# Will this change to a Trainium2 kernel pass its check?

The kernel runs 3 model parts in a row (gemma, jetmoe, whisper) on the 8 cores of one Trainium2 chip. It is written with Tile and Bass and kept as a source tree under src/, which a build step joins into one file. The check builds it, runs it in the instruction-level simulator with the race detector on, and compares the outputs with a reference. The source before the change passes.

## The change

~~~diff
--- a/src/common/plan.py
+++ b/src/common/plan.py
@@ -43,11 +43,11 @@
     spans = [_at(_GEMMA, name, offset + 8192 * i, 8192) for name, offset, count in places for i in range(count)]
     return {f"slot{i}": span for i, span in enumerate(spans)}
 _JETMOE = {
-    **_slots(("mixT", 0, 3), ("w0", 0, 3), ("w1", 0, 1), ("wr", 0, 1), ("wd", 0, 3)),
+    "shared": _at(_GEMMA, "mixT", 0, 16896),
+    **_slots(("mixT", 16896, 1), ("w0", 0, 3), ("w1", 0, 1), ("work", 0, 2), ("wr", 0, 1), ("wd", 0, 3)),
     "xT": _at(_GEMMA, "w1", 8192, 16384),
-    "xrest": _at(_GEMMA, "mixT", 24576, 2048),
-    "shared": _at(_GEMMA, "work", 0, 16896),
-    "early": _at(_GEMMA, "work", 16896, 5504),
+    "xrest": _at(_GEMMA, "mixT", 25088, 2048),
+    "early": _at(_GEMMA, "work", 16384, 5504),
     "gates": _GEMMA["gates"],
     "route": _at(_GEMMA, "h2", 13824, 4512),
     "zeros": _at(_GEMMA, "wr", 8192, 1024),
@@ -62,7 +62,7 @@
     "junk": _at(_GEMMA, "hid", 0, 4096),
     "late_junk": _at(_GEMMA, "h2", 13824, 4096),
     "hs": _at(_GEMMA, "part0", 2048, 1408),
-    "send": _at(_GEMMA, "work", 0, 8192),
+    "send": _at(_GEMMA, "mixT", 0, 8192),
     "dense_a": _at(_GEMMA, "hid", 0, 11264),
     "dense_b": _at(_GEMMA, "rows", 0, 11264),
     "dense_w": _GEMMA["h2"],
@@ -70,16 +70,18 @@
 _WHISPER = {
     "x": _at(_GEMMA, "mine", 3584, 2560),
     "load1": _at(_JETMOE, "sg", 0, 18432),
-    "load2": _JETMOE["hs_all"],
-    "load3": _at(_JETMOE, "shared", 8192, 8704),
+    "load4": _at(_JETMOE, "hs", 0, 2560),
     "keep": _GEMMA["keep"],
     "temp": _at(_GEMMA, "mine", 0, 3584),
-    "w_mid": _at(_JETMOE, "slot0", 0, 17408),
-    "small": _at(_JETMOE, "slot0", 17408, 8192),
-    "w_up": _at(_JETMOE, "slot3", 0, 18432),
-    "land2": _at(_JETMOE, "slot3", 18432, 6144),
-    "w_down": _at(_JETMOE, "slot6", 0, 15872),
-    "land": _at(_JETMOE, "slot6", 15872, 8704),
+    "load2": _JETMOE["hs_all"],
+    "load3": _at(_JETMOE, "shared", 8192, 6400),
+    "w_mid": _at(_JETMOE, "shared", 14592, 13056),
+    "small": _at(_JETMOE, "slot5", 0, 8192),
+    "mem": _at(_JETMOE, "slot5", 8192, 5120),
+    "w_up": _at(_JETMOE, "slot1", 0, 18432),
+    "land2": _at(_JETMOE, "slot1", 18432, 6144),
+    "w_down": _at(_JETMOE, "slot4", 0, 15872),
+    "land": _at(_JETMOE, "slot4", 15872, 8704),
     "memT": _at(_JETMOE, "slot8", 0, 15360),
     "kv": _at(_JETMOE, "slot8", 15360, 8448),
     "kv_in": _at(_JETMOE, "slot7", 0, 6912),
--- a/src/jetmoe/order.py
+++ b/src/jetmoe/order.py
@@ -10,7 +10,8 @@
 from src.jetmoe.loads import keep_own_rows, load_own_gates, load_ring, load_shared, weight_pieces
 from src.jetmoe.overflow import dense, load_flag, overflow_counts, overflow_flag, overflow_limits
 from src.jetmoe.plan import (
-    add_slots, last_bank, open_exchange, place_early, place_experts, place_ring, place_routed, place_send, place_start,
+    add_slots, last_bank, open_exchange, place_early, place_experts, place_ring, place_routed, place_send, place_shared,
+    place_start,
 )
 from src.jetmoe.route import (
     count_routed, load_slots_in_use, load_window_starts, make_tables, number_slots, owner_totals, pick_mine,
@@ -18,7 +19,9 @@
 )
 from src.jetmoe.routed import Pipeline, gate_section, up_section
 from src.jetmoe.shared import shared_activate, shared_gather, shared_products, shared_rows_exchange
-def begin_ring(k):
+def begin_loads(k):
+    place_shared(k)
+    load_shared(k)
     k.pieces, k.fed = weight_pieces(k.ins), 0
     place_ring(k)
 def feed(k, end, after=None):
@@ -27,7 +30,6 @@
     k.fed = end
 def first_part(k):
     place_early(k)
-    load_shared(k)
     load_own_gates(k)
     rest = by_core(k, PE, k.nc.tensor, {"rest_at": lambda r: MAIN if r < N_CORES - 1 else 0})
     k.rest_at = rest["rest_at"]
--- a/src/jetmoe/plan.py
+++ b/src/jetmoe/plan.py
@@ -14,10 +14,11 @@
 def place_x(k):
     k.x_main = k.map.tile("xT", "x_main", [P, TB, N_CORES, 2, P])
     k.x_rest = k.map.tile("xrest", "x_rest", [P, TB, 2, P])
+def place_shared(k):
+    k.ws = k.map.tile("shared", "ws", [P, 2, ND, FSL])
+    k.wsd = k.map.tile("shared", "wsd", [P, FSJ, DSL])
 def place_early(k):
     m: Space = k.map
-    k.ws = m.tile("shared", "ws", [P, 2, ND, FSL])
-    k.wsd = m.tile("shared", "wsd", [P, FSJ, DSL])
     k.gates_own = m.tile("early", "gates_own", [OWN, E])
     k.lower = m.tile("early", "lower", [P, P])
     k.iota1 = m.tile("early", "iota1", [P, CAP], F32)
--- a/src/schedule.py
+++ b/src/schedule.py
@@ -11,7 +11,7 @@
 from src.jetmoe.dispatch import input_columns
 from src.jetmoe.loads import load_gates
 from src.jetmoe.order import (
-    begin_ring, begin_start, end, fall_back, feed, finish_batch, first_part, fourth_part, last_tile, projections, rows,
+    begin_loads, begin_start, end, fall_back, feed, finish_batch, first_part, fourth_part, last_tile, projections, rows,
     registers, scale_tile, second_part, share_tile, start_rows, take_tile, third_part,
 )
 from src.jetmoe.plan import place_gates, place_x as place_x_jetmoe
@@ -26,11 +26,11 @@
     place_gates(j)
     load_gates(j)
     first_units(g)
-    begin_ring(j)
-    feed(j, 6)
+    begin_loads(j)
+    feed(j, 4)
     other_units(g, 1)
     g.map.free("w1")
-    feed(j, 7)
+    feed(j, 5)
     other_units(g, 2)
 def gemma_to_jetmoe(g, j):
     place_x_jetmoe(j)
--- a/src/whisper/loads.py
+++ b/src/whisper/loads.py
@@ -3,10 +3,9 @@
 def vectors(k):
     first = [(k.rowsA[n : n + 1], s) for n, s in enumerate(("g_a", "b_a"))]
     first += [(k.b_qkv[:, n], "b_" + s) for n, s in enumerate("qkv")] + [(k.b_ck[:], "b_ck")]
+    first += [(k.rowsO[n : n + 1], s) for n, s in enumerate(("b_o", "b_co", "b_down"))] + [(k.b_cq[:], "b_cq")]
     norms = [(k.rowsB[n : n + 1], s) for n, s in enumerate(("g_c", "b_c", "g_m", "b_m"))]
-    rest = [(k.rowsO[n : n + 1], s) for n, s in enumerate(("b_o", "b_co", "b_down"))]
-    rest += [(k.b_cv[:], "b_cv"), (k.b_cq[:], "b_cq")]
-    groups = (([k.rowsA, k.b_qkv, k.b_ck], first), ([k.rowsB], norms), ([k.rowsO, k.b_cv, k.b_cq], rest))
+    groups = (([k.rowsA, k.b_qkv, k.b_ck, k.rowsO, k.b_cq], first), ([k.rowsB, k.b_cv], norms + [(k.b_cv[:], "b_cv")]))
     return [Load(tiles, [(dst, as_row(k.ins[s])) for dst, s in rows]) for tiles, rows in groups]
 def halves(tiles, src):
     return [whole(tile, src[:, 5 * n : 5 * n + 5]) for n, tile in enumerate(tiles)]
@@ -14,7 +13,7 @@
     return whole(k.mem[f], by_tile(k.ins["mem"])[:, f])
 def load_first(k):
     w_qkv = [whole(w, by_partition(k.ins["w_" + s])) for w, s in zip(k.w_qkv, "qkv")]
-    k.stream.section("whisper_first", [*vectors(k), *w_qkv])
+    k.stream.section("whisper_first", [vectors(k)[0], *w_qkv])
 def load_second(k, after):
     wo = k.ins["w_o"][:, :].rearrange("(i r) c -> r i c", r=320)
     mid = k.ins["w_o"][:, :].rearrange("(i r) c -> i r c", r=320)[:, 128:192].rearrange("i (s q) c -> i s (q c)", q=2)
@@ -22,7 +21,8 @@
     middle = Load([k.w_oC], [(k.w_oC[:].rearrange("p q c -> p (q c)"), mid)])
     up_bias = Load([k.b_up], [(k.b_up[:], as_row(k.ins["b_up"]))])
     keys = [mem(k, 0), *halves(k.w_ck, by_partition(k.ins["w_ck"])), mem(k, 1), mem(k, 2)]
-    k.stream.section("whisper_second", [*keys, full, middle, mem(k, 3), up_bias], after=after, window=(3, 3))
+    loads = [*keys, vectors(k)[1], full, middle, mem(k, 3), up_bias]
+    k.stream.section("whisper_second", loads, after=after, window=(3, 3))
 def middle_loads(k):
     w_cq = whole(k.w_cq, by_partition(k.ins["w_cq"]))
     groups = [mem(k, 4), w_cq, mem(k, 5)], halves(k.w_cv, by_partition(k.ins["w_cv"]))
--- a/src/whisper/plan.py
+++ b/src/whisper/plan.py
@@ -13,10 +13,10 @@
     k.rowsO = m.tile("load1", "rowsO", [3, CW])
     k.b_cq = m.tile("load1", "b_cq", [1, CW])
     k.mem = [m.tile("load2", f"mem{f}", [P, D]) for f in range(4)]
-    k.b_cv = m.tile("load2", "b_cv", [1, 320])
+    k.b_cv = m.tile("load3", "b_cv", [1, 320])
     k.w_oO = m.tile("load3", "w_oO", [P, N_CORES, CW])
     k.w_oC = m.tile("load3", "w_oC", [P, 2, CW])
-    k.rowsA = m.tile("load3", "rowsA", [2, D])
+    k.rowsA = m.tile("load4", "rowsA", [2, D])
     k.rowsB = m.tile("load3", "rowsB", [4, D])
     k.b_qkvb = m.tile("keep", "b_qkvb", [T, 3, CW])
     k.lnA = m.tile("keep", "lnA", [P, NK, 2], F32)
@@ -36,7 +36,7 @@
     k.v = m.tile("temp", "v", [T, CW])
 def place_middle(k):
     m = k.map
-    k.mem += [m.tile("w_mid", f"mem{f}", [P, D]) for f in (4, 5)]
+    k.mem += [m.tile("mem", f"mem{f}", [P, D]) for f in (4, 5)]
     k.w_cq = m.tile("w_mid", "w_cq", [P, NK, CW])
     k.w_cv = [m.tile("w_mid", f"w_cv{n}", [P, 5, 320]) for n in range(2)]
     k.w_coO = m.tile("w_mid", "w_coO", [P, N_CORES, CW])
~~~

## Review

The diff moves the jetmoe spans shared, send, slots and xrest among the gemma spans mixT and work in src/common/plan.py. The question for this read is where those gemma spans lie, how long each is, and which jetmoe spans share bytes under the map.

~~~text
$ cat -n src/common/plan.py | sed -n '1,80p'
1	SBUF_BYTES = 212_832
2	BANK_BYTES = 2048
3	N_BANKS = 8
4	def _stack(base, sizes):
5	    spans = {}
6	    for name, size in sizes.items():
7	        spans[name] = (base, size)
8	        base += size
9	    return spans
10	def _end(spans, name):
11	    return sum(spans[name])
12	_GEMMA = _stack(
13	    0,
14	    {
15	        "x": 18432,
16	        "xT": 18432,
17	        "wqkv": 18432,
18	        "mixT": 18432,
19	        "wo": 9216,
20	        "h2": 18432,
21	        "wr": 9216,
22	        "w0": 24576,
23	        "w1": 24576,
24	        "w2": 24576,
25	        "work": 22400,
26	        "keep": 4288,
27	        "gates": 256,
28	    },
29	)
30	_ALL = {"const": (_end(_GEMMA, "gates"), 1568)}
31	def _at(spans, name, offset, size):
32	    return (spans[name][0] + offset, size)
33	_GEMMA |= {
34	    "wd": (0, 41472),
35	    "hid": (41472, 9216),
36	    "part0": (50688, 4608),
37	    "parts": _at(_GEMMA, "h2", 0, 9216),
38	    "part1": _at(_GEMMA, "h2", 9216, 4608),
39	    "rows": _at(_GEMMA, "w2", 0, 18432),
40	    "mine": _at(_GEMMA, "w2", 18432, 4736),
41	}
42	def _slots(*places):
43	    spans = [_at(_GEMMA, name, offset + 8192 * i, 8192) for name, offset, count in places for i in range(count)]
44	    return {f"slot{i}": span for i, span in enumerate(spans)}
45	_JETMOE = {
46	    **_slots(("mixT", 0, 3), ("w0", 0, 3), ("w1", 0, 1), ("wr", 0, 1), ("wd", 0, 3)),
47	    "xT": _at(_GEMMA, "w1", 8192, 16384),
48	    "xrest": _at(_GEMMA, "mixT", 24576, 2048),
49	    "shared": _at(_GEMMA, "work", 0, 16896),
50	    "early": _at(_GEMMA, "work", 16896, 5504),
51	    "gates": _GEMMA["gates"],
52	    "route": _at(_GEMMA, "h2", 13824, 4512),
53	    "zeros": _at(_GEMMA, "wr", 8192, 1024),
54	    "routed": _at(_GEMMA, "w1", 8192, 16384),
55	    "rows": (24576, 16256),
56	    "hs_all": _at(_GEMMA, "hid", 0, 11264),
57	    "arrive": _at(_GEMMA, "h2", 0, 8192),
58	    "near": _at(_GEMMA, "h2", 8192, 10240),
59	    "sg": _at(_GEMMA, "rows", 0, 14784),
60	    "keep": _at(_GEMMA, "wd", 16384, 2048),
61	    "temp": _at(_GEMMA, "wd", 18432, 3584),
62	    "junk": _at(_GEMMA, "hid", 0, 4096),
63	    "late_junk": _at(_GEMMA, "h2", 13824, 4096),
64	    "hs": _at(_GEMMA, "part0", 2048, 1408),
65	    "send": _at(_GEMMA, "work", 0, 8192),
66	    "dense_a": _at(_GEMMA, "hid", 0, 11264),
67	    "dense_b": _at(_GEMMA, "rows", 0, 11264),
68	    "dense_w": _GEMMA["h2"],
69	}
70	_WHISPER = {
71	    "x": _at(_GEMMA, "mine", 3584, 2560),
72	    "load1": _at(_JETMOE, "sg", 0, 18432),
73	    "load2": _JETMOE["hs_all"],
74	    "load3": _at(_JETMOE, "shared", 8192, 8704),
75	    "keep": _GEMMA["keep"],
76	    "temp": _at(_GEMMA, "mine", 0, 3584),
77	    "w_mid": _at(_JETMOE, "slot0", 0, 17408),
78	    "small": _at(_JETMOE, "slot0", 17408, 8192),
79	    "w_up": _at(_JETMOE, "slot3", 0, 18432),
80	    "land2": _at(_JETMOE, "slot3", 18432, 6144),
~~~

Those lines gave the placement: mixT begins at 55296 (18432+18432+18432), new shared covers 55296 to 72192, slot0 ends at 80384, and slot5 and slot6 cover 184320 to 200704 in work. Hazard named: ring slots in work may meet live gemma tiles. The question for schedule.py, changed by the diff, is what is freed before each feed.

~~~text
$ cat -n src/schedule.py | sed -n '18,97p'
18	from src.whisper.config import D as D_WHISPER
19	from src.whisper.loads import load_first
20	from src.whisper.order import (
21	    before_x, cross_half, first_norm, first_residual, mlp_half as whisper_mlp, queries, self_attention,
22	)
23	from src.whisper.plan import open_exchange, place_first, place_late, place_middle, place_small, place_x
24	def gemma(g, j):
25	    attention_half(g)
26	    place_gates(j)
27	    load_gates(j)
28	    first_units(g)
29	    begin_ring(j)
30	    feed(j, 6)
31	    other_units(g, 1)
32	    g.map.free("w1")
33	    feed(j, 7)
34	    other_units(g, 2)
35	def gemma_to_jetmoe(g, j):
36	    place_x_jetmoe(j)
37	    place_output(g, j.x_main, j.x_rest)
38	    j.x = in_place(g.out_all, D_JETMOE)
39	    def hand_on(t):
40	        input_columns(j, g.ex_out, t, g.x1[:, t, :])
41	    first_part(j)
42	    feed(j, 8)
43	    down_tile(g, 0, hand_on)
44	    down_tile(g, 1, hand_on)
45	    second_part(j)
46	    down_tile(g, 2, hand_on)
47	    third_part(j)
48	    down_tile(g, 3, hand_on, lambda: fourth_part(j))
49	    g.map.free("wd", "hid")
50	    g.ex_out.release(g.part[0])
51	    g.map.free("part0")
52	    begin_start(j)
53	    take_tile(j, 0)
54	    registers(j)
55	    scale_tile(j, 0)
56	    share_tile(j, 0)
57	    output_columns(g, 2)
58	    take_tile(j, 1)
59	    hand_on(2)
60	    scale_tile(j, 1)
61	    sum_parts(g, 3)
62	    share_tile(j, 1, lambda: share(g, 3, "z"))
63	    take_tile(j, 2)
64	    output_columns(g, 3)
65	    scale_tile(j, 2)
66	    share_tile(j, 2, lambda: hand_on(3))
67	    feed(j, 10, g.ex_out.last_send)
68	    last_tile(j)
69	    for t in range(NT):
70	        store_gemma(g, t)
71	    end_gemma(g)
72	def jetmoe(g, j, w):
73	    g.map.free("rows")
74	    fall_back(j)
75	    j.map.free("keep", "temp")
76	    feed(j, len(j.pieces) - LATE)
77	    place_x(w)
78	    projections(j, w.x_landing)
79	def jetmoe_to_whisper(j, w):
80	    def hand_on(k, i):
81	        cols = batch_columns(i)
82	        n = min(cols.stop, D_WHISPER) - cols.start
83	        if n > 0:
84	            to_everyone(k.ex, w.x_landing, slice(cols.start, cols.start + n), k.near[i][0:OWN:TB, 0, 0:n])
85	    start_rows(j)
86	    place_first(w)
87	    load_first(w)
88	    feed(j, len(j.pieces))
89	    rows(j)
90	    place_middle(w)
91	    w.warm = Warm(w, j.warm.zeros)
92	    before_x(w)
93	    for i in range(len(BATCHES)):
94	        finish_batch(j, i, hand_on)
95	    end(j)
96	def whisper(j, w):
97	    open_exchange(w)
~~~

The schedule showed begin_ring after first_units, feed to 6 and 7 around the free of w1, and feed to 8 after first_part. Which gemma tiles are placed on mixT, wo, w0, work and h2, and where are they freed? Gemma's plan, the sibling of src/jetmoe/plan.py in the diff, likely tells.

~~~text
$ cat -n src/gemma/plan.py | sed -n '24,98p'
24	    k.mixT = [m.tile("mixT", f"mixT{t}", [P, N_CORES, 2, P]) for t in range(NT)]
25	    k.cs = m.tile("w1", "cs", [P, 3, T])
26	    k.rot = m.tile("w1", "rot", [P, 2, NT, P])
27	    k.k_mine = [m.tile("w2", f"k_mine{u}", [P, 256]) for u in range(2)]
28	    k.v_mine = [m.tile("w2", f"v_mine{u}", [P, 2, P]) for u in range(2)]
29	    k.k_raw = [m.tile("w1", f"k_raw{u}", [P, 2, 256]) for u in range(2)]
30	    k.kT = [m.tile("w1", f"kT{u}", [P, 2, 256]) for u in range(2)]
31	    k.v = [m.tile("w1", f"v{u}", [P, 2, 2, P]) for u in range(2)]
32	    k.tmp_k = [m.tile("w1", f"tmp_k{i}", [P, 2, 256]) for i in range(2)]
33	    k.tmp_q = [m.tile("w1", f"tmp_q{i}", [P, 2, P]) for i in range(2)]
34	    k.q_raw = [m.tile("w1", f"q_raw{i}", [P, 2, P]) for i in range(2)]
35	    k.qT = [m.tile("w2", f"qT{t}", [P, 2, P]) for t in range(NT)]
36	    k.mix = [m.tile("w2", f"mix{t}", [P, 2, P]) for t in range(NT)]
37	    k.att = [
38	        m.tiles("w2", [(f"th{i}", [P, 384], F32), (f"p{i}", [P, 384]), (f"pT{i}", [P, 384])])
39	        | m.tiles("work", [(f"st{i}", [P, 8], F32)])
40	        for i in range(2)
41	    ]
42	    k.yg = [m.tile("w2", f"yg{t}", [P, COLS], F32) for t in range(NT)]
43	    k.junk = m.tile("keep", "junk", [P, COLS])
44	    k.junk_x = m.tile("w2", "junk_x", [P, D])
45	    k.sx, k.sx_eps, k.ra = (m.tile("work", name, [P, NT], F32) for name in ("sx", "sx_eps", "ra"))
46	def place_mlp(k):
47	    m = k.map
48	    k.h_main = m.tile("h2", "h_main", [P, NT, 16, P])
49	    k.h_rest = m.tile("h2", "h_rest", [P, NT, 2, P])
50	    k.row = {n: m.tile("work", f"row_{n}", [P, P], F32) for n in "yx"}
51	    k.rows = {n: m.tile("work", f"rows_{n}", [P, P], F32) for n in "yx"}
52	    k.mine = [m.tile("keep", f"mine{t}", [P, 8], F32) for t in range(NT)]
53	    k.r = [m.tile("keep", f"roots{t}", [P, 8], F32) for t in range(NT)]
54	    k.x1 = m.tile("keep", "x1_mine", [P, NT, COLS])
55	    k.x1T = [(m.tile("work", f"x1T{t}", [P, 2, P]), m.tile("work", f"x1r{t}", [16, 2, P])) for t in range(NT)]
56	    k.r2 = m.tile("work", "r2", [P, NT, P], F32)
57	    k.diag = m.tile("work", "diag", [P, P], F32)
58	    k.gate = m.tile("work", "gate", [P, T], F32)
59	    k.gelu = [m.tile("work", f"gelu{i}", [P, T]) for i in range(2)]
60	    k.up = [m.tile("work", f"up{i}", [P, T]) for i in range(2)]
61	def open_early(k):
62	    landing = [*k.k_raw, *k.v, *k.mixT, *k.rows.values(), k.h_main, k.h_rest]
63	    k.ex = k.net.open(landing, sends=24, lanes=6)
64	def place_hidden(k):
65	    m = k.map
66	    m.free("x", "xT", "wqkv", "mixT", "wo")
67	    k.hid = [m.tile("hid", f"hid{g}", [P, 3, T]) for g in range(NG)]
68	    k.w_down = [m.tile("wd", f"w_down{i}", [P, D]) for i in range(NF)]
69	def place_output(k, *hand_over):
70	    m = k.map
71	    m.free("h2", "w2", "wr", "work")
72	    k.part = [m.tile(f"part{i}", f"part{i}", [P, N_CORES, COLS]) for i in range(2)]
73	    k.parts = [m.tile("parts", f"parts{i}", [P, N_CORES, COLS]) for i in range(2)]
74	    k.y2 = [m.tile("mine", f"y2_{i}", [P, COLS], F32) for i in range(2)]
75	    k.row["z"], k.rows["z"] = (m.tile("mine", name, [P, P], F32) for name in ("row_z", "rows_z"))
76	    k.out_all = [m.tile("rows", f"out{t}", [P, N_CORES, COLS]) for t in range(NT)]
77	    landing = [k.rows["z"], *k.parts, *k.out_all, *hand_over]
78	    k.ex_out = k.net.open(landing, sends=NT * (3 + len(hand_over)), lanes=8)
~~~

The schedule also calls place_ring through begin_loads and later place_send in the diff's jetmoe plan. The question is whether the ring pools are entered all at once while work is still gemma's, and when jetmoe's shared, send and slots are freed or entered.

~~~text
$ cat -n src/jetmoe/plan.py | sed -n '1,80p'
1	from src.common.arena import Space
2	from src.common.ring import Ring
3	from src.common.types import BF16, F32, I32, N_CORES, P
4	from src.jetmoe.config import (
5	    BATCHES, CAP, D, DSL, E, FSJ, FSL, IN_SBUF, ND, NF, N_BANKS, OWN, PIECE, RING, T, TB, batch_width,
6	)
7	def place_gates(k):
8	    k.gates = k.map.tile("gates", "gates", [P, TB, E])
9	    k.gT16 = k.map.tile("gates", "gT16", [P, ND])
10	    k.g_own16, k.g_own = (
11	        [k.map.tile("gates", f"g_{part}{n}", [rows, 2], dtype) for part, rows in (("main", P), ("rest", 16))]
12	        for n, dtype in enumerate((BF16, F32))
13	    )
14	def place_x(k):
15	    k.x_main = k.map.tile("xT", "x_main", [P, TB, N_CORES, 2, P])
16	    k.x_rest = k.map.tile("xrest", "x_rest", [P, TB, 2, P])
17	def place_early(k):
18	    m: Space = k.map
19	    k.ws = m.tile("shared", "ws", [P, 2, ND, FSL])
20	    k.wsd = m.tile("shared", "wsd", [P, FSJ, DSL])
21	    k.gates_own = m.tile("early", "gates_own", [OWN, E])
22	    k.lower = m.tile("early", "lower", [P, P])
23	    k.iota1 = m.tile("early", "iota1", [P, CAP], F32)
24	    k.before = m.tile("early", "before", [P, E + 1])
25	    k.pair = m.tile("early", "pair", [P, OWN])
26	    k.is_mine = m.tile("early", "is_mine", [P, E], F32)
27	    k.total = m.tile("early", "total", [P, E])
28	    k.gT = m.tile("early", "gT", [P, ND], F32)
29	    k.pos1 = m.tile("early", "pos1", [P, TB, E], F32)
30	    k.pick = m.tile("early", "pick", [P, TB, CAP])
31	    k.starts = m.tile("early", "starts", [1, E + 1], I32)
32	    k.weigh = m.tile("early", "weigh", [P, 2, OWN])
33	    k.groups = m.tile("early", "groups", [P, N_CORES + 1])
34	    k.limit = m.tile("early", "limit", [N_CORES + 1, 1], F32)
35	    k.flag = m.tile("early", "flag", [1, 1], I32)
36	    k.ssq, k.mean = (m.tile("early", name, [P, TB], F32) for name in ("ssq", "mean"))
37	    k.rstd = m.tile("early", "rstd", [P, TB], F32)
38	    k.x_send = [(m.tile("early", f"x_send{i}", [P, 2, P]), m.tile("early", f"xr_send{i}", [16, 2, P])) for i in range(2)]
39	def place_ring(k):
40	    k.ring = Ring(k.sems, RING)
41	def add_slots(k, end):
42	    for n in range(len(k.ring.slots), end):
43	        k.ring.slots.append(k.map.tile(f"slot{n}", f"slot{n}", [P, PIECE]))
44	def place_start(k):
45	    m = k.map
46	    k.sx = m.tile("rows", "sx", [P, D])
47	    k.hT = m.tile("rows", "hT", [P, ND, CAP])
48	    k.hsT = m.tile("rows", "hsT", [P, 2, T])
49	    k.s_send = m.tile("rows", "s_send", [P, TB, DSL])
50	    k.slot_rstd = m.tile("rows", "slot_rstd", [P, CAP], F32)
51	    k.sg_shared = m.tile("rows", "sg_shared", [P, FSL], F32)
52	    k.hs = [m.tile("hs", f"hs{b}", [P, FSL]) for b in range(TB)]
53	    k.rs_wide = [m.tile("rows" if b == TB - 1 else "keep", f"rs_wide{b}", [P, 2, P]) for b in range(TB)]
54	    k.rs_parts = [m.tile("temp", name, [P, TB]) for name in ("rs_hi", "rs_lo")]
55	    k.junk = []
56	    k.bank = [m.bank("all", [P, 512], turn=i) for i in range(N_BANKS - 1)]
57	def last_bank(k):
58	    k.bank.append(k.map.bank("all", [P, 512], turn=N_BANKS - 1))
59	def place_experts(k):
60	    m = k.map
61	    k.hs_all = m.tile("hs_all", "hs_all", [P, FSJ, T])
62	    k.y_recv = [m.tile("arrive", f"y_recv{i}", [P, 2, batch_width(i)]) for i in range(len(BATCHES))]
63	    k.near, k.far = [], []
64	    for i, in_sbuf in enumerate(IN_SBUF):
65	        n, rows = batch_width(i), T - in_sbuf * OWN
66	        k.near.append(m.tile("near", f"near{i}", [P, in_sbuf // 2, n]))
67	        k.far.append([k.nc.dram_tensor(f"far{i}", [rows, n], k.near[i].dtype)] if rows else [])
68	    k.sg = m.tile("sg", "sg", [P, NF, CAP], F32)
69	def place_routed(k):
70	    k.map.free("xT", "xrest")
71	    k.hid = k.map.tile("routed", "hid", [P, NF, CAP])
72	    k.yw = k.map.tile("routed", "yw", [P, ND, 2, N_CORES, 16])
73	def place_send(k):
74	    k.map.free("shared")
75	    k.y_send = [k.map.tile("send", f"y_send{i}", [P, 2, batch_width(i)]) for i in range(len(BATCHES))]
76	def open_exchange(k, *hand_over):
77	    landing = [k.hs_all, k.sx[0:OWN, :], *k.y_recv, *k.near, *(far for fars in k.far for far in fars), *hand_over]
78	    k.ex = k.net.open(landing, sends=3 + 2 * len(BATCHES) + len(hand_over) * 2, lanes=7)
~~~

Those lines showed place_hidden freeing mixT and wo, place_output freeing work and h2, place_routed freeing xT and xrest, place_send freeing shared, and add_slots placing each slot only as the feed reaches it. Where are the other spans freed, such as slots, hs and w0, and where is each placing function called?

~~~text
$ grep -rnE 'free\(|place_\w+\(|load_shared\(|load_second\(|add_slots\(|last_bank\(|shared_\w+\(' src
src/jetmoe/dispatch.py:20:    k.map.free(region)
src/jetmoe/down.py:86:        shared_down_products(k, p)
src/jetmoe/down.py:88:        take_shared_rows(k, p)
src/jetmoe/overflow.py:80:    m.free("dense_w")
src/jetmoe/overflow.py:82:    m.free("dense_w")
src/jetmoe/overflow.py:89:    m.free("dense_w", "dense_a", "dense_b")
src/jetmoe/shared.py:6:def shared_bank(k, b):
src/jetmoe/shared.py:8:def shared_products(k, b):
src/jetmoe/shared.py:9:    out = shared_bank(k, b)[:, 0 : 2 * FSL].rearrange("p (n f) -> p n f", n=2)
src/jetmoe/shared.py:15:def shared_activate(k, b, sem=None):
src/jetmoe/shared.py:16:    nc, bank = k.nc, shared_bank(k, b)
src/jetmoe/shared.py:30:def shared_turn(k):
src/jetmoe/shared.py:38:def shared_gather(k):
src/jetmoe/shared.py:46:def shared_down_banks(k):
src/jetmoe/shared.py:48:def shared_down_products(k, p):
src/jetmoe/shared.py:50:        place = shared_down_banks(k)[b // 2][:, ts(b % 2, DSL)]
src/jetmoe/shared.py:56:def take_shared_rows(k, p):
src/jetmoe/shared.py:57:    for n, bank in enumerate(shared_down_banks(k)):
src/jetmoe/shared.py:60:def shared_rows_exchange(k):
src/jetmoe/order.py:23:    place_ring(k)
src/jetmoe/order.py:25:    add_slots(k, min(end, RING))
src/jetmoe/order.py:29:    place_early(k)
src/jetmoe/order.py:30:    load_shared(k)
src/jetmoe/order.py:54:    k.map.free("route")
src/jetmoe/order.py:56:    place_start(k)
src/jetmoe/order.py:66:    steps = shared_products(k, b)
src/jetmoe/order.py:70:    shared_activate(k, b)
src/jetmoe/order.py:75:    last_bank(k)
src/jetmoe/order.py:90:    place_experts(k)
src/jetmoe/order.py:94:    k.hs_arrivals = shared_gather(k)
src/jetmoe/order.py:96:    place_routed(k)
src/jetmoe/order.py:98:    k.map.free("sg", "hs")
src/jetmoe/order.py:99:    place_send(k)
src/jetmoe/order.py:104:    k.map.free("hs_all")
src/jetmoe/order.py:107:    k.map.free(*(f"slot{i}" for i in range(RING)), "routed")
src/jetmoe/order.py:108:    shared_rows_exchange(k)
src/jetmoe/order.py:116:    k.map.free("rows", "early", "send", "arrive")
src/jetmoe/plan.py:7:def place_gates(k):
src/jetmoe/plan.py:14:def place_x(k):
src/jetmoe/plan.py:17:def place_early(k):
(88 lines in all)
~~~

The list, cut at 40 of 88, put these frees in src/jetmoe/order.py: sg and hs at 98, hs_all at 104, slots at 107, send and early at 116. Which functions hold these frees, and does place_first or place_middle, called in src/schedule.py, run after the free of each span it reuses?

~~~text
$ cat -n src/jetmoe/order.py | sed -n '20,99p'
20	from src.jetmoe.shared import shared_activate, shared_gather, shared_products, shared_rows_exchange
21	def begin_ring(k):
22	    k.pieces, k.fed = weight_pieces(k.ins), 0
23	    place_ring(k)
24	def feed(k, end, after=None):
25	    add_slots(k, min(end, RING))
26	    load_ring(k, k.fed, end, after)
27	    k.fed = end
28	def first_part(k):
29	    place_early(k)
30	    load_shared(k)
31	    load_own_gates(k)
32	    rest = by_core(k, PE, k.nc.tensor, {"rest_at": lambda r: MAIN if r < N_CORES - 1 else 0})
33	    k.rest_at = rest["rest_at"]
34	    k.nc.scalar.preload_act_table(AF.Silu)
35	    make_tables(k)
36	    overflow_limits(k)
37	    count_routed(k)
38	def second_part(k):
39	    number_slots(k)
40	    pick_mine(k)
41	    owner_totals(k)
42	def third_part(k):
43	    window_starts(k)
44	    owned_products(k)
45	    overflow_counts(k)
46	    owned_positions(k)
47	    weigh_rows(k)
48	def fourth_part(k):
49	    overflow_flag(k)
50	    weigh_turn(k)
51	def registers(k):
52	    load_slots_in_use(k)
53	    load_flag(k)
54	    k.map.free("route")
55	def begin_start(k):
56	    place_start(k)
57	    k.warm = Warm(k, make_zeros(k, "zeros"), lambda bank: k.bank[bank])
58	def take_tile(k, b):
59	    gather_tile(k, b)
60	    sum_squares(k, b)
61	    keep_own_rows(k, b)
62	def scale_tile(k, b):
63	    norm_scale(k, b)
64	    slot_scales_prepare(k, b)
65	def share_tile(k, b, meanwhile=lambda: None):
66	    steps = shared_products(k, b)
67	    run(steps, 1)
68	    meanwhile()
69	    run(steps)
70	    shared_activate(k, b)
71	FALL_BACK = "fall_back"
72	def last_tile(k):
73	    for earlier in range(TB - 1):
74	        slot_scales(k, earlier)
75	    last_bank(k)
76	    k.tc.mark_branch_hint_location(FALL_BACK, "LikelyTaken", [PE, DVE, POOL])
77	    gather_tile(k, TB - 1)
78	    keep_own_rows(k, TB - 1)
79	def last_scale(k):
80	    sum_squares(k, TB - 1, "late_junk")
81	    scale_tile(k, TB - 1)
82	def fall_back(k):
83	    with k.tc.If(k.overflows > 0, label=FALL_BACK):
84	        last_scale(k)
85	        dense(k)
86	def projections(k, *hand_over):
87	    evacuate_gathered(k, (0, 1, 2, 4))
88	    last_scale(k)
89	    evacuate_gathered(k, (3, 5))
90	    place_experts(k)
91	    k.p = Pipeline(k)
92	    open_exchange(k, *hand_over)
93	    gate_section(k, k.p)
94	    k.hs_arrivals = shared_gather(k)
95	    load_window_starts(k)
96	    place_routed(k)
97	    up_section(k, k.p)
98	    k.map.free("sg", "hs")
99	    place_send(k)
~~~

Projections frees sg and hs at line 98 and then places send over shared, at a point before src/schedule.py calls place_first. The question for the rest of the file is whether hs_all, slots, routed, send and early are freed before place_first and place_middle.

~~~text
$ cat -n src/jetmoe/order.py | sed -n '98,125p'
98	    k.map.free("sg", "hs")
99	    place_send(k)
100	def start_rows(k):
101	    for arrival in k.hs_arrivals:
102	        arrival.wait()
103	    down_start_section(k, k.p)
104	    k.map.free("hs_all")
105	def rows(k):
106	    down_section(k, k.p)
107	    k.map.free(*(f"slot{i}" for i in range(RING)), "routed")
108	    shared_rows_exchange(k)
109	    k.arrivals = [send_rows(k, i) for i in range(len(BATCHES))]
110	def finish_batch(k, i, hand_on):
111	    sum_batch(k, i, k.arrivals[i])
112	    hand_on(k, i)
113	    collect(k, i)
114	def end(k):
115	    k.ex.settle()
116	    k.map.free("rows", "early", "send", "arrive")
~~~

Those lines showed hs_all freed at 104 before place_first and slots plus routed at 107 before place_middle; send and early live until line 116. Still open is the gemma side: src/gemma/order_mlp.py is a likely home of first_units. Does place_hidden run there before the new earlier load of shared, and when is w0 freed?

~~~text
$ cat -n src/gemma/order_mlp.py | sed -n '1,60p'
1	from src.common.order import run
2	from src.gemma.config import NT
3	from src.gemma.down import output_columns, partial, send_parts, sum_parts
4	from src.gemma.loads import load_down, load_gate_up
5	from src.gemma.mlp import gate_up, gate_up_wide
6	from src.gemma.oproj import mlp_input, mlp_scale, residual, share
7	from src.gemma.plan import place_hidden
8	def first_units(k):
9	    place_hidden(k)
10	    s0, s1, s2, s3 = (mlp_scale(k, t) for t in range(NT))
11	    u0, u1, u2, u3 = (gate_up(k, t) for t in range(NT))
12	    run(u0, 1)
13	    share(k, 2, "x")
14	    mlp_input(k, 2)
15	    run(u0, 1)
16	    residual(k, 3)
17	    run(u0, 1)
18	    run(s0, 1)
19	    share(k, 3, "x")
20	    mlp_input(k, 3)
21	    run(u1, 1)
22	    run(s0)
23	    run(u0)
24	    run(u1, 1)
25	    run(s1, 1)
26	    run(u1, 1)
27	    run(s1)
28	    run(u1)
29	    run(u2, 3)
30	    run(s2, 1)
31	    k.ex.settle()
32	    load_gate_up(k, 2, None)
33	    load_down(k)
34	    run(u3, 1)
35	    run(s2)
36	    run(u2)
37	    run(s3, 1)
38	    run(u3, 2)
39	    run(s3)
40	    run(u3)
41	    k.map.free("w0")
42	def other_units(k, g):
43	    for j in range(3):
44	        gate_up_wide(k, g, j, 3 * (g - 1) + j)
45	def down_tile(k, t, hand_on, meanwhile=lambda: None):
46	    chunks, last = partial(k, t), t == NT - 1
47	    run(chunks, 1)
48	    if t > 1:
49	        share(k, t - 2, "z")
50	    run(chunks, 2)
51	    meanwhile()
52	    run(chunks, 1)
53	    if t > 1:
54	        output_columns(k, t - 2)
55	    if last:
56	        sum_parts(k, t - 1)
57	    run(chunks)
58	    if last:
59	        share(k, t - 1, "z")
60	    send_parts(k, t)
~~~

place_hidden at line 9 frees mixT and wo, settle at line 31 follows, and w0 is freed at line 41, so the new loads of shared and slots 0 to 3 come after those frees. Still open from the earlier list: does shared_down_products at src/jetmoe/down.py:86 read wsd after place_send freed shared?

~~~text
$ cat -n src/jetmoe/down.py | sed -n '42,112p'
42	            sems = [ends[blk]] if fb == NF - 1 and blk in ends else []
43	            sems += [p.descending] * ((n, fb, blk) == (0, 0, 0))
44	            p.signal(mm, *(sems + [p.freed] * ((a, c) == order[-1])))
45	def cut_windows(k, p, g, name):
46	    if name not in CUT_BANKS[g]:
47	        return
48	    nc, b = k.nc, CUT_BANKS[g][name]
49	    at, n = DOWN_BANKS[b]
50	    getattr(nc, name).wait_ge(p.full[g], 1)
51	    sums = SUMS.of_bank(k.bank[b], n)
52	    for c in range(N_CORES):
53	        src = sums[:, :, bass.ds(k.start_of[c], WIN)].rearrange("p a (u r) -> p a u r", u=2)
54	        dst = k.yw[:, at : at + n, :, c, :]
55	        last = nc.vector.tensor_copy(dst, src) if name == "vector" else nc.scalar.copy(dst, src)
56	    last.then_inc(p.cut[g], 1)
57	def turn_windows(k, p, g):
58	    nc, ident = k.nc, k.const.ident
59	    first, n = GROUPS[g]
60	    nc.tensor.wait_ge(p.cut[g], len(CUT_BANKS[g]))
61	    if g == 0:
62	        nc.tensor.wait_ge(p.sent, 2)
63	    if g and TURN_BANKS[g] == TURN_BANKS[g - 1]:
64	        nc.tensor.wait_ge(p.rows[g - 1], 2)
65	    for u, b in enumerate(TURN_BANKS[g]):
66	        tb = k.bank[b][:].bitcast(BF16)
67	        for a in range(n):
68	            mm = nc.tensor.transpose(tb[:, ts(a, P)], k.yw[:, first + a, u].rearrange("p s r -> p (s r)"), ident[:])
69	            p.signal(mm, *[p.turned[g]] * (a == n - 1))
70	def copy_rows(k, p, g, name):
71	    u, width = ("vector", "scalar").index(name), GROUPS[g][1] * P
72	    i, at = in_batch(g)
73	    src, dst = k.bank[TURN_BANKS[g][u]][:].bitcast(BF16)[:, 0:width], k.y_send[i][:, u, at : at + width]
74	    step(getattr(k.nc, name), [(p.turned[g], u + 1)], lambda: copy(k.nc, (DVE, ACT)[u], dst, src), p.rows[g])
75	def rows_done(k, p):
76	    done = {(p.rows[groups[-1]], 2): [k.y_send[i]] for i, groups in enumerate(BATCHES)}
77	    slots = k.ring.holding(2 * N_PIECES, 2 * N_PIECES + len(DOWN))
78	    done[p.rows[N_GROUPS - 1], 2] += [k.yw, k.const.ident, k.hid, *k.bank, *slots]
79	    return done
80	def down_start_section(k, p):
81	    slots = k.ring.holding(2 * N_PIECES, 2 * N_PIECES + START)
82	    done = {(p.descending, 1): [k.hid, *k.bank, *slots], (p.sent, 2): [k.s_send, k.hs_all, k.wsd]}
83	    with critical(k, "down_start", done):
84	        down_pieces(k, p, range(0, SHARED_AT))
85	        k.nc.tensor.wait_ge(p.upped, N_BANKS)
86	        shared_down_products(k, p)
87	        down_pieces(k, p, range(SHARED_AT, START))
88	        take_shared_rows(k, p)
89	def down_section(k, p):
90	    with critical(k, "down", rows_done(k, p)):
91	        hold(k.nc.tensor, k.ring.holding(2 * N_PIECES, 2 * N_PIECES + START))
92	        turn_windows(k, p, 0)
93	        down_pieces(k, p, range(START, len(DOWN)))
94	        for g in (1, 2, 3):
95	            turn_windows(k, p, g)
96	        for name in ("vector", "scalar"):
97	            cut_windows(k, p, 0, name)
98	            copy_rows(k, p, 0, name)
99	            for g in (1, 2, 3):
100	                cut_windows(k, p, g, name)
101	            for g in (1, 2, 3):
102	                copy_rows(k, p, g, name)
103	        k.nc.gpsimd.wait_ge(p.freed, SEND_BEHIND)
~~~

down.py:82 ties wsd to the down_start section, which ends before place_first; the diff keeps send at 8192 bytes, inside ws if ws precedes wsd, so wsd stays whole. Open: load_shared now runs in begin_loads ahead of the ring. What queue, section and wait do load_shared and load_ring use?

~~~text
$ cat -n src/jetmoe/loads.py | sed -n '1,70p'
1	import concourse.bass as bass
2	from src.common.registers import by_core
3	from src.common.stream import Load, by_partition, by_tile, whole
4	from src.common.types import ACT, N_CORES, P, SP, ts
5	from src.jetmoe.config import COLS, D, DOWN, MAIN, ND, N_MAIN, N_PIECES, OWN, PIECE, QOWN, TB
6	def load_gates(k):
7	    loads = [whole(k.gates, by_tile(k.ins["gates"])), whole(k.gT16, by_partition(k.ins["g_m"]))]
8	    k.stream.section("jetmoe_gates", loads)
9	def turned_rows(dst, src, step=2):
10	    cores = src[0 : N_MAIN // 2 * COLS, :].rearrange("(R q) f -> R q f", q=COLS)
11	    main = cores[:, 0:MAIN].rearrange("R (p j) f -> p R j f", j=2)
12	    tiles = dst[:, 0:N_MAIN, :].rearrange("p (R j) f -> p R j f", j=2)
13	    pieces = [(tiles[:, :, j : j + step], main[:, :, j : j + step]) for j in range(0, 2, step)]
14	    firsts = [COLS * r + MAIN for r in range(N_CORES - 1)] + [COLS * (N_CORES - 1)]
15	    for r, first in enumerate(firsts):
16	        rows = src[first : first + COLS - MAIN, :].rearrange("(i j) f -> i j f", j=2)
17	        pieces.append((dst[ts(r, P // N_CORES), N_MAIN:ND, :], rows))
18	    return pieces
19	def load_shared(k):
20	    slices = [p for n, name in enumerate(("w_sg", "w_su")) for p in turned_rows(k.ws[:, n], k.ins[name])]
21	    loads = [Load([k.ws], slices), whole(k.wsd, by_partition(k.ins["w_sd"]))]
22	    k.stream.section("jetmoe_shared", loads)
23	def load_own_gates(k):
24	    last = N_CORES - 1
25	    at = by_core(k, ACT, k.nc.scalar, {
26	        "own_gates": lambda r: QOWN * r,
27	        "own_main": lambda r: min(COLS * r, D - MAIN),
28	        "own_rest": lambda r: COLS * r + (MAIN if r < last else 0),
29	    })
30	    gates = [(k.gates_own[b::TB, :], k.ins["gates"][bass.ds(at["own_gates"] + P * b, QOWN), :]) for b in range(TB)]
31	    spans = (at["own_main"], MAIN), (at["own_rest"], COLS - MAIN)
32	    gains = [
33	        (tile[:], k.ins["g_m"][bass.ds(first, n)].rearrange("(p j) -> p j", j=2))
34	        for tile, (first, n) in zip(k.g_own16, spans)
35	    ]
36	    k.stream.aside(k.nc.scalar, gains + gates)
37	def load_ring(k, first, end, after=None):
38	    k.stream.section(f"ring{first}", [k.ring.feed(first, k.pieces[first:end])], after=after)
39	def keep_own_rows(k, b):
40	    for _, rank in k.net.topology.arms(SP):
41	        k.nc.sync.dma_start(out=k.sx[OWN + b : P : TB, :], in_=k.x[b][ts(rank, QOWN), :])
42	def weight_pieces(ins):
43	    pieces = []
44	    for name in ("w_gate", "w_up"):
45	        v = ins[name][:, :, :].rearrange("o (p j) f -> p (o j f)", p=P)
46	        pieces += [(v[:, ts(c, PIECE)], (PIECE,)) for c in range(N_PIECES)]
47	    v = ins["w_down"][:, :, :].rearrange("o (fb p) d -> p (o fb) d", p=P)
48	    pieces += [(v[:, r : r + nr, c * P : (c + nc) * P], (nr, nc * P)) for r, nr, c, nc in DOWN]
49	    return pieces
~~~

load_shared uses stream section jetmoe_shared and load_ring uses sections named by first piece; their queue and waits stay open. The diff moves rowsA, rowsB and b_cv and splits their loads. Where is load_second called against the readers of these rows, and which further Whisper spans of src/common/plan.py reuse jetmoe bytes?

~~~text
$ grep -rnE 'JETMOE\[|_at\(_JETMOE|rowsB|rowsA|b_cv\b|load_second\(|place_(small|late|middle)\(k|map\.free\("(load|w_|small|mem|land)|^RING|^D, |^CW' src
src/jetmoe/config.py:32:RING = 11
src/whisper/prologue.py:62:        return feature_columns(k, k.rowsB, k.lnB, bank([P, NK, 4]))
src/whisper/prologue.py:66:            product(nc, ps[:, m, 0:4], k.rowsB[:, own_columns(k, m)], k.const.ident[:4, :4])
src/whisper/prologue.py:71:        spread_row(k, ps[:], k.b_cv[:])
src/whisper/config.py:5:CW = 160
src/whisper/config.py:22:    for n in ("b_ck", "b_cv"):
src/whisper/order.py:28:    feature_columns(k, k.rowsA, k.lnA, k.map.bank("ln_rows", [P, NK, 2]))()
src/whisper/order.py:31:    load_second(k, ln1_normalize(k))
src/whisper/order.py:146:    look_back(k.nc, [k.x_landing, *k.w_qkv, *k.w_ck, *k.mem[:4], k.w_oO, k.w_oC, k.rowsB, k.rowsO, k.b_up])
src/whisper/plan.py:16:    k.b_cv = m.tile("load2", "b_cv", [1, 320])
src/whisper/plan.py:19:    k.rowsA = m.tile("load3", "rowsA", [2, D])
src/whisper/plan.py:20:    k.rowsB = m.tile("load3", "rowsB", [4, D])
src/whisper/plan.py:37:def place_middle(k):
src/whisper/plan.py:52:def place_small(k):
src/whisper/plan.py:65:def place_late(k):
src/whisper/loads.py:4:    first = [(k.rowsA[n : n + 1], s) for n, s in enumerate(("g_a", "b_a"))]
src/whisper/loads.py:6:    norms = [(k.rowsB[n : n + 1], s) for n, s in enumerate(("g_c", "b_c", "g_m", "b_m"))]
src/whisper/loads.py:8:    rest += [(k.b_cv[:], "b_cv"), (k.b_cq[:], "b_cq")]
src/whisper/loads.py:9:    groups = (([k.rowsA, k.b_qkv, k.b_ck], first), ([k.rowsB], norms), ([k.rowsO, k.b_cv, k.b_cq], rest))
src/whisper/loads.py:18:def load_second(k, after):
src/common/plan.py:72:    "load1": _at(_JETMOE, "sg", 0, 18432),
src/common/plan.py:73:    "load2": _JETMOE["hs_all"],
src/common/plan.py:74:    "load3": _at(_JETMOE, "shared", 8192, 8704),
src/common/plan.py:77:    "w_mid": _at(_JETMOE, "slot0", 0, 17408),
src/common/plan.py:78:    "small": _at(_JETMOE, "slot0", 17408, 8192),
src/common/plan.py:79:    "w_up": _at(_JETMOE, "slot3", 0, 18432),
src/common/plan.py:80:    "land2": _at(_JETMOE, "slot3", 18432, 6144),
src/common/plan.py:81:    "w_down": _at(_JETMOE, "slot6", 0, 15872),
src/common/plan.py:82:    "land": _at(_JETMOE, "slot6", 15872, 8704),
src/common/plan.py:83:    "memT": _at(_JETMOE, "slot8", 0, 15360),
src/common/plan.py:84:    "kv": _at(_JETMOE, "slot8", 15360, 8448),
src/common/plan.py:85:    "kv_in": _at(_JETMOE, "slot7", 0, 6912),
src/common/plan.py:86:    "residual": _JETMOE["early"],
src/common/plan.py:87:    "late1": _at(_JETMOE, "rows", 0, 12288),
src/common/plan.py:88:    "residual2": _at(_JETMOE, "rows", 12288, 3968),
src/common/plan.py:89:    "late2": _JETMOE["arrive"],
src/common/exchange.py:5:RING = 42
~~~

load_second runs at src/whisper/order.py:31 after rowsA is read at 28; rowsB and b_cv are read in src/whisper/prologue.py:62-71, whose order against line 31 was not shown. Among the other Whisper spans, the diff shortens w_mid from 17408 to 13056 bytes and adds mem with 5120. Open: what does a section of src/common/stream.py wait for, on which queue, and how are a Load's copies counted?

~~~text
$ cat -n src/common/stream.py | sed -n '1,80p'
1	from dataclasses import dataclass
2	from src.common.order import start_after
3	from src.common.steps import critical
4	from src.common.types import P
5	N_SEMS = 24
6	@dataclass
7	class Load:
8	    tiles: list
9	    pieces: list
10	def by_partition(ap):
11	    rest = " ".join("abc"[: len(ap.shape) - 1])
12	    return ap.rearrange(f"(p k) {rest} -> p k {rest}", p=P)
13	def by_tile(ap):
14	    rest = " ".join("abc"[: len(ap.shape) - 1])
15	    return ap.rearrange(f"(t p) {rest} -> p t {rest}", p=P)
16	def as_row(ap):
17	    return ap.rearrange("(o n) -> o n", o=1)
18	def in_steps(tile, src, step):
19	    return Load([tile], [(tile[:, i : i + step], src[:, i : i + step]) for i in range(0, tile.shape[1], step)])
20	def whole(tile, src):
21	    return Load([tile], [(tile[:], src)])
22	class Stream:
23	    def __init__(self, tc, sems):
24	        self.tc, self.nc, self.sems = tc, tc.nc, sems
25	        self.turns = sems.many("load", N_SEMS)
26	        self.began = sems.one("stream_began")
27	        self.turn = 0
28	    def _listed(self, load, counts, done):
29	        for dst, src in load.pieces:
30	            sem = self.turns[self.turn % N_SEMS]
31	            self.turn += 1
32	            counts[sem] = counts.get(sem, 0) + 16
33	            done.setdefault((sem, counts[sem]), []).extend(load.tiles)
34	            yield sem, counts[sem], dst, src
35	    def section(self, name, loads, after=None, window=None):
36	        counts, done, queue = {}, {}, []
37	        for load in loads:
38	            if isinstance(load, Load):
39	                queue.extend(self._listed(load, counts, done))
40	            else:
41	                done.setdefault((self.began, 1), []).extend(load.listed())
42	                queue.append(load)
43	        sync, landed = self.nc.sync, []
44	        with critical(self, name, done) as section:
45	            if after is not None:
46	                start_after(self.tc, section, after)
47	            if (self.began, 1) in done:
48	                sync.nop().then_inc(self.began, 1)
49	            for item in queue:
50	                if not isinstance(item, tuple):
51	                    item.load(sync)
52	                    continue
53	                sem, value, dst, src = item
54	                if window and len(landed) >= max(window):
55	                    sync.wait_ge(*landed[-window[1]])
56	                if len(landed) >= N_SEMS:
57	                    sync.wait_ge(*landed[-N_SEMS])
58	                sync.dma_start(out=dst, in_=src).then_inc(sem, 16)
59	                landed.append((sem, value))
60	    def behind(self, pieces, earlier):
61	        for n, (dst, src) in enumerate(pieces):
62	            load = self.nc.sync.dma_start(out=dst, in_=src)
63	            if n == 0:
64	                start_after(self.tc, load.ins, earlier)
65	    def aside(self, engine, pieces):
66	        for dst, src in pieces:
67	            engine.dma_start(out=dst, in_=src)
~~~

stream.py showed that a section passes its tiles to critical under done, issues on sync and counts 16 per copy. The list of readers did not show the prologue order against line 31 or where place_middle stands against each reader; both stay open, weighed as small. The question for the check is whether the shifted spans and earlier shared load hold.

## Verdict

1. The change moves shared to mixT, leaves one slot behind it, puts slots 5 and 6 in work, loads shared before the ring, and rearranges Whisper's spans and row loads.
2. Bytes: mixT starts at 18432+18432+18432=55296. Offsets 16896 (shared), +8192=25088 (slot0) and +2048=27136 (xrest) stay within mixT plus wo, 18432+9216=27648. In work, slots end at 16384, where early starts; 16384+5504=21888 is below 22400.
3. Gemma: place_hidden frees mixT and wo at order_mlp.py:9; settle is line 31, w0 is freed at line 41, and begin_loads follows first_units. place_output frees work and wr before feed to 8 places slots 5 to 7. Slot numbers agree with the feeds 4, 5, 8.
4. Send takes 8192 bytes of shared, as before. down.py:82 releases wsd in down_start, which precedes place_first. load3 starts after send, and w_mid at 8192+6400=14592, placed after slots are freed at order.py:107; 14592+13056=27648 ends with wo. Load4 follows the free of hs at line 98.
5. Queue: sections issue on sync (stream.py:43-58); the section with slots 5 and 6 likely waits for work, as shared did.
6. Open: the insides of critical and Ring, and the prologue's reads of rowsB and b_cv against load_second. That late load weighs most; Tile likely orders it. The kernel likely passes.

Forecast: passes.

## The check

~~~text
tile_stack_gemma_jetmoe_whisper.py: 50 modules, 3262 lines
Relative error of output 0 in the simulator: 7.934e-03
Relative error of output 1 in the simulator: 8.977e-03
Relative error of output 2 in the simulator: 1.010e-02
1 passed
~~~

## What the pass rests on

The check passed, so the shifted spans and the earlier shared load held in that run. Place_send frees shared while down.py:82 still names wsd afterwards. What does src/common/arena.py, the home of Space imported by src/jetmoe/plan.py, do when a tile is placed over a freed or a live one?

~~~text
$ cat -n src/common/arena.py | sed -n '1,80p'
1	from src.common.plan import BANKS, BANK_BYTES, N_BANKS, PLAN, SBUF_BYTES
2	from src.common.types import BF16, F32, I32
3	_BYTES = {BF16: 2, F32: 4, I32: 4}
4	_ALIGN = 32
5	def bytes_of(shape, dtype):
6	    size = _BYTES[dtype]
7	    for n in shape[1:]:
8	        size *= n
9	    return -(-size // _ALIGN) * _ALIGN
10	class Arena:
11	    def __init__(self, sbuf, psum):
12	        self.sbuf, self.psum = sbuf, psum
13	        self.claims = {}
14	        self.names = set()
15	        self.bank_tiles = 0
16	    def claim(self, layer, region):
17	        key = layer, region
18	        if key not in self.claims:
19	            start, size = PLAN[layer][region]
20	            assert start % _ALIGN == 0 and start + size <= SBUF_BYTES, key
21	            for other, (lo, hi, _) in self.claims.items():
22	                assert start + size <= lo or hi <= start, f"{key} lies on {other}, which is not free"
23	            self.claims[key] = [start, start + size, 0]
24	        return self.claims[key]
25	    def tile(self, layer, region, name, shape, dtype):
26	        claim, size = self.claim(layer, region), bytes_of(shape, dtype)
27	        start, end, used = claim
28	        assert start + used + size <= end, f"{layer} {region}: no room for {name}, {used} + {size} of {end - start}"
29	        assert (layer, name) not in self.names, f"two tiles of {layer} are named {name}"
30	        self.names.add((layer, name))
31	        claim[2] += size
32	        return self.sbuf.tile(list(shape), dtype, name=f"{layer}_{name}", offset=start + used)
33	    def bank(self, layer, bank, shape, dtype, name):
34	        assert 0 <= bank and bank + -(-bytes_of(shape, dtype) // BANK_BYTES) <= N_BANKS
35	        self.bank_tiles += 1
36	        return self.psum.tile(list(shape), dtype, name=f"{layer}_{name}_{self.bank_tiles}", offset=bank * BANK_BYTES)
37	class Space:
38	    def __init__(self, arena, layer):
39	        self.arena, self.layer = arena, layer
40	    def tile(self, region, name, shape, dtype=BF16):
41	        return self.arena.tile(self.layer, region, name, shape, dtype)
42	    def tiles(self, region, specs):
43	        return {name: self.tile(region, name, *spec) for name, *spec in specs}
44	    def free(self, *regions):
45	        for region in regions:
46	            del self.arena.claims[self.layer, region]
47	    def banks(self, what):
48	        return BANKS[self.layer][what]
49	    def bank(self, what, shape, dtype=F32, turn=0):
50	        bank = BANKS[self.layer].get(what, what)
51	        bank = bank[turn % len(bank)] if isinstance(bank, tuple) else bank
52	        return self.arena.bank(self.layer, bank, shape, dtype, what)
~~~

arena.py showed that free deletes a claim and that claim asserts when a new region meets one still held; tile then takes its offset from the claim. Slot5 starts with work, which place_output frees before feed to 8. The question is whether the feed limit of 5 is what keeps slot5 off gemma's live work tiles.

The changed plan puts slot5 and slot6 in the work span, where gemma's gelu, up and gate tiles stay claimed until place_output frees the span in gemma_to_jetmoe. The second feed in gemma stops at 5, so add_slots places slot5 afterwards, in the feed to 8. With a limit of 6, add_slots places slot5 before the last other_units, while the claim on work is held. The assertion at src/common/arena.py:22 should then reject the build, naming slot5 and work, before Tile's scheduler or the simulator runs.

~~~diff
--- a/src/schedule.py
+++ b/src/schedule.py
@@ -30,7 +30,7 @@
     feed(j, 4)
     other_units(g, 1)
     g.map.free("w1")
-    feed(j, 5)
+    feed(j, 6)
     other_units(g, 2)
 def gemma_to_jetmoe(g, j):
     place_x_jetmoe(j)
~~~

The build should be refused with an AssertionError from the arena, saying that jetmoe's slot5 lies on gemma's work, which is not free; no core should run and no output should be compared.

~~~text
tile_stack_gemma_jetmoe_whisper.py: 50 modules, 3262 lines
src/main.py:17: in tile_stack_gemma_jetmoe_whisper_kernel
src/schedule.py:110: in schedule__run_program
src/schedule.py:33: in schedule__gemma
src/jetmoe/order.py:28: in jetmoe_order__feed
src/jetmoe/plan.py:44: in jetmoe_plan__add_slots
src/common/arena.py:41: in tile
src/common/arena.py:26: in tile
src/common/arena.py:22: in claim
E   AssertionError: ('jetmoe', 'slot5') lies on ('gemma', 'work'), which is not free
1 failed
~~~

## Why

src/common/arena.py accepts the changed plan because it finds no claim held on the bytes of each region when that region is first placed. place_hidden frees mixT and wo before begin_loads places shared and the feed to 4 places slot0. The feeds inside gemma stop at 4 and 5, so slot5 and slot6, which lie in work, are placed by the feed to 8, after place_output frees work. The changed kernel passed with these limits; with the second raised to 6, arena.py:22 refused the build, because slot5 lay on gemma's work. The runs do not isolate the earlier load of shared, the new place of send or Whisper's regrouped row loads. In these runs, jetmoe regions over work held when placed after place_output, and a slot placed there earlier was refused.

Read before the verdict: src/common/plan.py:1-80, src/schedule.py:18-97, src/gemma/plan.py:24-98, src/jetmoe/plan.py:1-80, src/jetmoe/order.py:20-99, src/jetmoe/order.py:98-125, src/gemma/order_mlp.py:1-60, src/jetmoe/down.py:42-112, src/jetmoe/loads.py:1-70, src/common/stream.py:1-80.
